# Will this change to a Trainium2 kernel pass its check?

The kernel runs 3 model parts in a row (persimmon, moonl, qwen317) on the 8 cores of one Trainium2 chip. It is written with Tile and Bass and kept as a source tree under src/, which a build step joins into one file. The check builds it, runs it in the instruction-level simulator with the race detector on, and compares the outputs with a reference. The source before the change passes.

## The change

~~~diff
--- a/src/common/exchange.py
+++ b/src/common/exchange.py
@@ -41,6 +41,12 @@
                 masks = [get_cc_xor_peer_info(first + r, r).peer_dma_mask for r in range(1, CORES)]
                 count = sum(engines(m, i).bit_count() for m in masks for i in range(len(pages)))
                 self.call.wait_inc(sem, count, acquire=[page[:] for page, _ in pages])
+    def to_all(self, pages):
+        for page, rows in pages:
+            self.stack_rows(page[:], rows)
+    def store_whole(self, out, pages, tiles):
+        for t, (page, _) in zip(tiles, pages):
+            self.job.sp.dma_start(out[128 * t : 128 * t + 128, :], page[:])
     def store(self, out, pages, tiles):
         for t, (page, rows) in zip(tiles, pages):
             self.job.sp.dma_start(out[128 * t : 128 * t + 16, :], rows)
--- a/src/common/products.py
+++ b/src/common/products.py
@@ -11,15 +11,15 @@
         for k in range(blocks):
             last = pe.matmul(bank.f32[:tokens, :], rows(k), weights(k, cut), start=k == 0, stop=k == blocks - 1)
         full = job.P.tick(last)
+        if ahead:
+            hold(job.dve, full)
+            early = ahead(n, bank.f32)
+            hold(job.act, early)
         if n % 2:
             hold(job.dve, full)
-            if ahead:
-                job.dve.tensor_copy(*ahead(n, bank.f32))
             bank.free = job.V.tick(job.dve.tensor_copy(out[:, cut], bank.f32[:tokens, :]))
         else:
             hold(job.act, full)
-            if ahead:
-                job.act.activation(*ahead(n, bank.f32), Act.Copy)
             bank.free = job.A.tick(job.act.activation(out[:, cut], bank.f32[:tokens, :], Act.Copy))
         marks.append(bank.free)
     return marks, full
--- a/src/ending.py
+++ b/src/ending.py
@@ -29,18 +29,11 @@
             copy()
     x.gather(m.group1[:], own[:])
     with job.section():
-        gate_up.blocks(0, range(0, 2))
-        middle.split_tokens(job, normed)
-        gate_up.blocks(0, range(2, 3))
+        gate_up.blocks(0, range(0, 3))
         summed = middle.sum_rows(job, 2, m.ring(4, 5, 6, 7))
-    x.stack_rows(m.splits[:].rearrange("p j n -> p (j n)"), m.split_rows[16:32].rearrange("p j n -> p (j n)"))
-    with job.section():
         gated = gate_up.blocks(0, range(3, HIDDEN_BLOCKS))
         job.result([m.group0], [gated])
-        arrived = gate_up.blocks(1, range(1))
-        qwen317_plan.load_output(job, [arrived])
-        qwen317_plan.load_values(job, [arrived])
-        gate_up.blocks(1, range(1, 2))
+        gate_up.blocks(1, range(2))
         normed = middle.norm_rows(job, middle.root(job, summed))
         gated = gate_up.blocks(1, range(2, HIDDEN_BLOCKS))
         job.result([m.group1], [gated])
@@ -51,17 +44,26 @@
     x.gather(m.group2[:], own[:])
     down(4, 0, 1)
     with job.section():
-        gate_up.blocks(2, range(1))
-        enter.columns(job, m.recv5, m.splits, m.banks[6])
+        arrived = gate_up.blocks(2, range(1))
+        qwen317_plan.load_values(job, [arrived])
+        qwen317_plan.load_output(job, [arrived])
+        enter.columns(job, m.recv5, m.banks[6])
         gate_up.blocks(2, range(1, 2))
         enter.measure(job, m.banks[7])
-        read = project.project(job, m.banks[5])
+        project.project(job, m.banks[5])
+        tail.rows_out(job, 0, m.ring(6, 7))
+        attend.turn(job, flip_bank)
+        tail.rows_out(job, 1, m.ring(6, 7))
+    tiles, pages = tail.pages(job, (0, 1))
+    x.to_first(pages)
+    with job.tc.If(job.rank < 1):
+        x.store(job.outs[1], pages, tiles)
+    with job.section():
         gated = gate_up.blocks(2, range(2, HIDDEN_BLOCKS))
         job.result([m.group2], [gated])
         job.act.preload_act_table_set("natural_log_exp_and_others")
-        scored = attend.scores(job, m.banks[6], flip_bank)
-        finish.clear(job, [read])
-        softened = attend.soften(job, m.banks[6], scored)
+        scored = attend.scores(job, m.banks[5])
+        softened = attend.soften(job, m.banks[5], scored)
         divided = attend.divide(job, softened)
     down(2)
     with job.section():
@@ -69,23 +71,16 @@
     down(3)
     with job.section():
         mixed = attend.values(job, m.banks[7])
-        tail.rows_out(job, 0, banks)
-        finish.product(job, mixed, m.banks[5])
-    x.gather(m.partials3[:], m.y3[:].rearrange("p (k c) -> p k c", k=1))
+        finish.product(job, mixed, banks)
+    x.stack_rows(m.partials3[:], m.y3[:])
     with job.section():
-        tail.rows_out(job, 1, banks)
-    early = tail.pages(job, (0, 1))
-    x.to_first(early[1])
+        tail.rows_out(job, 2, m.ring(4, 5, 6))
+    tiles, pages = tail.pages(job, (2,))
+    x.to_all(pages)
     with job.section():
-        tail.rows_out(job, 2, banks)
-    late = tail.pages(job, (2,))
-    x.to_first(late[1])
-    with job.section():
-        copies = enter.pick(job, m.recv5, m.splits, banks)
-        finish.tokens(job, copies, m.banks[6])
-        finish.total(job, m.partials3, m.banks[6])
+        copies = enter.pick(job, m.recv5, banks)
+        finish.total(job, m.partials3, copies, m.ring(4, 5, 6, 7))
     with job.tc.If(job.rank < 1):
-        for tiles, pages in (early, late):
-            x.store(job.outs[1], pages, tiles)
+        x.store_whole(job.outs[1], pages, tiles)
         finish.store(job)
 
--- a/src/moonl/attention.py
+++ b/src/moonl/attention.py
@@ -28,10 +28,10 @@
         return self.mem.wo2[:, block, cut]
 def silence_copy(job):
     m = job.mem
-    job.touch(m.wo2, m.odd_flag)
+    job.touch(m.wo2, m.core_flags)
     hold(job.pool, job.wo2_mark, job.flag_mark)
     rows = m.wo2[:, 0, :]
-    job.wo2_ready = job.G.tick(job.pool.tensor_scalar(rows, rows, m.odd_flag[:], None, mybir.AluOpType.mult))
+    job.wo2_ready = job.G.tick(job.pool.tensor_scalar(rows, rows, m.core_flags[:, 0:1], None, mybir.AluOpType.mult))
 def begin(job, marks):
     return Attention(job, View(job, marks))
 
--- a/src/moonl/middle.py
+++ b/src/moonl/middle.py
@@ -43,15 +43,4 @@
     marks, job.normed2_read = flip_rows(job, block, rows, BLOCKS, banks, out, gain, None, normed, keep)
     job.result([out], marks)
     return out
-def split_tokens(job, summed):
-    m, act, dve = job.mem, job.act, job.dve
-    job.touch(m.res21)
-    hold(act, *summed)
-    src = m.res21[:].rearrange("r (p k) -> r k p", k=16)
-    runs = [m.split_rows[:, j, :].rearrange("r (k p) -> r k p", k=16) for j in range(2)]
-    high = job.A.tick(act.activation(runs[0], src, Act.Copy))
-    hold(dve, high)
-    low = job.V.tick(dve.tensor_tensor(runs[1], src, runs[0], Op.subtract))
-    job.tail_marks[1] = [*job.tail_marks[1], low]
-    job.result([m.split_rows], [low])
 
--- a/src/moonl/mlp.py
+++ b/src/moonl/mlp.py
@@ -37,13 +37,17 @@
     m = job.mem
     job.touch(m.hid2T, m.wdn2)
     if tokens is not None:
-        job.touch(tokens)
+        job.touch(tokens, m.res21, m.core_flags)
+        hold(job.dve, job.flag_mark)
     rows = lambda k: m.hid2T[:, k, HIDDEN_PLACES[tile], :]
     weights = lambda k, cut: m.wdn2[:, k, cut]
     last = slice(96, 128)
     def ahead(n, chunk):
         runs = tokens[last, :].rearrange("r (k p) -> r p k", k=16)[:, 32 * n : 32 * n + 32]
-        return runs, chunk[last, :].rearrange("r (p k) -> r p k", k=16)
+        columns = lambda ap: ap.rearrange("r (p k) -> r p k", k=16)
+        owned = columns(m.res21[:, 512 * n : 512 * n + 512])
+        add = job.dve.scalar_tensor_tensor(runs, owned, m.core_flags[:32, 1:2], columns(chunk[last, :]), Op.mult, Op.add)
+        return job.V.tick(add)
     chunks, wait = range(WIDTH // 512), (wait, *job.wdn2_marks)
     return partial_sums(job, banks, rows, HIDDEN_BLOCKS, weights, chunks, out, wait, ahead=None if tokens is None else ahead)
 
--- a/src/moonl/plan.py
+++ b/src/moonl/plan.py
@@ -2,6 +2,7 @@
 import numpy as np
 from src.common import attend
 from src.common.arena import BF16, F32
+from src.qwen317.config import SOURCE
 EIGHT, FOUR = ("core_a", "core_b", "hbm"), ("core_a", "core_b")
 SHARDS = {
     "moonl_w_q": (None, FOUR),
@@ -49,17 +50,15 @@
     put("room3", (128, 8), F32, 210816, (5, 11))
     put("own_angles", (48, 2, 2, 32), BF16, 210848, (1, 7))
     put("angles2", (128, 2, 5, 32), BF16, 211104, (1, 7))
-    put("odd_flag", (128, 1), F32, 211744, (0, 8))
+    put("core_flags", (128, 2), F32, 211744, (0, 10))
     put("qrz", (128, 2, 5, 128), BF16, 122880, (7, 8))
     put("wide_angles", (128, 2, 5, 128), BF16, 176896, (5, 7))
     put("latp", (128, 3, 5, 128), BF16, 173056, (7, 7))
     put("qt", (128, 384), F32, 135424, (7, 7))
     put("qx", (128, 384), F32, 136960, (7, 7))
     put("qraw", (128, 384), BF16, 138496, (7, 7))
-    for name, rows, at in (("00", 32, 77824), ("11", 32, 80896), ("21", 16, 83968), ("20", 48, 87040)):
-        put(f"yrows{name}", (rows, 1536), BF16, at, (11, 11))
-    put("split_rows", (32, 2, 1536), BF16, 98304, (9, 9))
-    put("splits", (128, 2, 1536), BF16, 173056, (9, 11))
+    for name, rows, at in (("00", 32, 173056), ("11", 32, 176128), ("21", 16, 83968), ("20", 48, 87040)):
+        put(f"yrows{name}", (rows, 1536), BF16, at, (10 if name < "2" else 11, 11))
     put("token_rows", (128, 1536), BF16, 43008, (9, 10))
     for t in range(5):
         put(f"leaf{t}", (128, 1536), BF16, {0: 24576, 1: 27648, 4: 30720, 2: 139264, 3: 142336}[t], (10, 11) if t in (0, 1, 4) else (11, 11))
@@ -68,7 +67,7 @@
         put(f"silu{i}", (128, 384), F32, 162816 + 8192 * i, (9, 10))
 def load_projections(job, after):
     m, ins, load = job.mem, job.ins, job.stream.load
-    job.touch(m.wq2, m.wkv, m.wlift, m.angles2, m.own_angles, m.odd_flag)
+    job.touch(m.wq2, m.wkv, m.wlift, m.angles2, m.own_angles, m.core_flags)
     odd = job.rank % 2
     by_block = lambda name: ins[f"moonl_{name}"].rearrange("(k p) c -> p k c", p=128)
     job.wkv_mark = load(m.wkv[:], by_block("w_kv"), after)
@@ -86,8 +85,9 @@
             half, at = t // 3, 16 * (t % 3)
             own = src[bass.ds(job.rank * 16 + 128 * t, 16), :]
             job.angle2_marks.append(load(m.own_angles[at : at + 16, half, j, :], own))
-    flags = job.nc.inline_tensor(np.repeat(np.array([[1.0], [0.0]], np.float32), 128, axis=1), name="odd_flags")
-    job.flag_mark = load(m.odd_flag[:], flags[bass.ds(odd, 1), :].rearrange("o p -> p o"))
+    values = [[1.0 - core % 2, 1.0 if core == SOURCE else 0.0] for core in range(8)]
+    flags = job.nc.inline_tensor(np.repeat(np.array(values, np.float32)[:, None], 128, axis=1), name="core_flags")
+    job.flag_mark = load(m.core_flags[:], flags[bass.ds(job.rank, 1)].rearrange("o p f -> p (o f)"))
 def load_attention(job, after):
     m, odd = job.mem, job.rank % 2
     job.touch(m.wo2)
--- a/src/qwen317/attend.py
+++ b/src/qwen317/attend.py
@@ -8,18 +8,21 @@
     flat = dst.rearrange("p b c -> p (b c)")
     places = bass.AP(tensor=flat.tensor, offset=flat.offset, ap=[flat.ap[0], [34, SEQUENCES], [1, GROUP]])
     return job.dve.tensor_copy(places, src.rearrange("p (b g) -> p b g", g=GROUP))
-def scores(job, bank, flip_bank):
+def turn(job, flip_bank):
     m, pe, dve = job.mem, job.pe, job.dve
-    job.touch(m.qkr3, m.spread_q, m.kcache, m.junk3, m.stats3, m.table16, bank.pair, flip_bank.pair)
+    job.touch(m.qkr3, m.spread_q, m.junk3, m.stats3, m.table16, flip_bank.pair)
     hold(pe, job.qk3_ready, flip_bank.free)
     flipped = job.P.tick(pe.transpose(flip_bank.b16[:, :ROWS], m.qkr3[:, 0, :], job.ident[:ROWS, :ROWS]))
     hold(dve, flipped, job.cleared)
-    flip_bank.free = job.V.tick(spread(job, m.spread_q[:], flip_bank.b16[:, :ROWS]))
+    flip_bank.free = job.spread3_ready = job.V.tick(spread(job, m.spread_q[:], flip_bank.b16[:, :ROWS]))
     hold(dve, job.qk3_ready)
     product = job.V.tick(dve.tensor_tensor(m.junk3[:], m.qkr3[:, 0, :], m.qkr3[:, 1, :], Op.mult))
     hold(dve, product)
     job.new_score = job.V.tick(dve.tensor_reduce(m.stats3[:, 6:7], m.junk3[:], AX.X, Op.add))
-    hold(pe, flip_bank.free, bank.free, *job.key_marks)
+def scores(job, bank):
+    m, pe = job.mem, job.pe
+    job.touch(m.spread_q, m.kcache, bank.pair)
+    hold(pe, job.spread3_ready, bank.free, *job.key_marks)
     for b in range(SEQUENCES):
         last = pe.matmul(bank.f32[:ROWS, :], m.spread_q[:, b, :], m.kcache[:, b, :], start=b == 0, stop=b == SEQUENCES - 1)
     return job.P.tick(last)
@@ -58,7 +61,7 @@
     flip_bank.free = job.pT3_ready = V.tick(dve.tensor_copy(m.pT3[:], flip_bank.b16[:, : ROWS * PAST_BLOCKS]))
 def values(job, bank):
     m, pe = job.mem, job.pe
-    job.touch(m.pT3, m.new3, m.vcache, m.v3, m.spread_o, bank.pair)
+    job.touch(m.pT3, m.new3, m.vcache, m.v3, bank.pair)
     hold(pe, job.pT3_ready, job.new3_ready, bank.free, *job.vcache_marks)
     out = bank.f32[:HEAD, :ROWS]
     pe.matmul(out, m.v3[:], m.new3[:], start=True, stop=False)
@@ -67,7 +70,7 @@
             at = ROWS * j + GROUP * b
             ends = b == SEQUENCES - 1 and j == PAST_BLOCKS - 1
             last = pe.matmul(out[:, GROUP * b : GROUP * b + GROUP], m.vcache[:, b, j, :], m.pT3[:, at : at + GROUP], start=False, stop=ends)
-    hold(job.dve, job.P.tick(last), job.output_cleared)
-    bank.free = job.V.tick(finish.spread(job, out))
+    hold(job.dve, job.P.tick(last))
+    bank.free = finish.heads(job, out)
     return bank.free
 
--- a/src/qwen317/enter.py
+++ b/src/qwen317/enter.py
@@ -2,41 +2,33 @@
 from src.common.norms import inverse_root
 from src.common.order import hold
 from src.common.tables import adder
-from src.qwen317.config import BLOCKS, EPS, GROUP, ROWS, SEQUENCES, SOURCE, WIDTH
+from src.qwen317.config import BLOCKS, EPS, GROUP, ROWS, SEQUENCES, WIDTH
 Op, Act = mybir.AluOpType, mybir.ActivationFunctionType
 RUN = 1536 // BLOCKS
-PIECES = ((slice(0, RUN), RUN), (slice(RUN, 128), 128 - RUN))
 def selections(job):
     m = job.mem
     job.touch(m.twice3, m.ones3, m.table16)
-    chosen = job.ident[:, SEQUENCES * SOURCE : SEQUENCES * SOURCE + SEQUENCES], adder(job, 0, SEQUENCES)
-    for j, columns in enumerate(chosen):
-        twice = m.twice3[:, j, :].rearrange("p (b g) -> p b g", g=GROUP)
-        job.pool.tensor_copy(twice, columns.unsqueeze(2).broadcast_to([128, SEQUENCES, GROUP]))
+    twice = m.twice3[:].rearrange("p (b g) -> p b g", g=GROUP)
+    job.pool.tensor_copy(twice, adder(job, 0, SEQUENCES).unsqueeze(2).broadcast_to([128, SEQUENCES, GROUP]))
     job.pool.memset(m.ones3[:], 1.0)
-def add(job, sources, bank, first=False, last=False):
-    m, pe = job.mem, job.pe
-    for k in range(BLOCKS):
-        for part, n in PIECES:
-            out, cut = bank.f32[part, ROWS * k : ROWS * k + ROWS], slice(RUN * k, RUN * k + n)
-            for j, (rows, which) in enumerate(sources):
-                start, stop = first and k == j == 0, last and k == BLOCKS - 1 and j == len(sources) - 1
-                end = pe.matmul(out, rows[:, cut], m.twice3[:, which, :], start=start, stop=stop)
-    return job.P.tick(end)
-def columns(job, stacked, splits, bank):
+def columns(job, stacked, bank):
     m, pe, act, dve, V = job.mem, job.pe, job.act, job.dve, job.V
     job.touch(m.x3T, m.h3T, m.squares3, m.twice3, m.width_gain3, bank.pair)
     hold(pe, job.turn3_ready, bank.free)
-    add(job, [(splits[:, j], 0) for j in range(2)], bank, first=True)
-    read = add(job, [(stacked, 1)], bank, last=True)
-    job.result([stacked, splits], [read])
+    for k in range(BLOCKS):
+        out, cut = bank.f32[:RUN, ROWS * k : ROWS * k + ROWS], slice(RUN * k, RUN * k + RUN)
+        last = pe.matmul(out, stacked[:, cut], m.twice3[:], start=k == 0, stop=k == BLOCKS - 1)
+    read = job.P.tick(last)
+    job.result([stacked], [read])
+    flat = m.x3T[:].rearrange("p k i -> p (k i)")
     hold(dve, read, *job.small3_marks)
-    flat = m.x3T[:].rearrange("p k i -> p (k i)")
-    bank.free = V.tick(dve.tensor_copy(flat, bank.f32))
+    bank.free = V.tick(dve.tensor_copy(flat[:RUN, :], bank.f32[:RUN, :]))
     hold(dve, bank.free)
+    again = V.tick(dve.tensor_copy(flat[RUN:, :], flat[: 128 - RUN, :]))
+    hold(dve, again)
     gain = m.width_gain3[:].unsqueeze(2).broadcast_to([128, BLOCKS, ROWS])
     job.h3_ready = V.tick(dve.tensor_tensor(m.h3T[:], m.x3T[:], gain, Op.mult))
-    hold(act, bank.free)
+    hold(act, again)
     job.squares3_ready = job.A.tick(act.activation(m.squares3[:], m.x3T[:], Act.Square))
 def measure(job, bank):
     m, pe, dve, V = job.mem, job.pe, job.dve, job.V
@@ -49,7 +41,7 @@
     bank.free = scaled = inverse_root(job, s(1), bank.f32[:ROWS, 0:1], 1.0 / WIDTH, EPS, job.P.tick(last))
     hold(dve, scaled, *job.small3_marks)
     job.pick3_ready = V.tick(dve.tensor_scalar(m.stats3[:, 13:15], m.pick[:, 0:2], s(1), None, Op.mult))
-def pick(job, stacked, splits, banks):
+def pick(job, stacked, banks):
     m, pe, copies = job.mem, job.pe, []
     job.touch(m.x3, m.twice3)
     order = m.x3[:].rearrange("b (p k) -> b k p", k=BLOCKS)
@@ -58,9 +50,7 @@
         job.touch(bank.pair)
         hold(pe, bank.free)
         out = bank.f32[:ROWS, : 4 * RUN]
-        for j in range(2):
-            pe.matmul(out, m.twice3[:, 0, :], splits[:, j, cut], start=j == 0, stop=False)
-        read = job.P.tick(pe.matmul(out, m.twice3[:, 1, :], stacked[:, cut], start=False, stop=True))
+        read = job.P.tick(pe.matmul(out, m.twice3[:], stacked[:, cut], start=True, stop=True))
         dst, src = order[:, 4 * i : 4 * i + 4], out.rearrange("b (k p) -> b k p", p=RUN)
         if i % 2:
             hold(job.act, read)
@@ -69,6 +59,6 @@
             hold(job.dve, read)
             bank.free = job.V.tick(job.dve.tensor_copy(dst, src))
         copies.append(bank.free)
-    job.result([stacked, splits], [read])
+    job.result([stacked], [read])
     return copies
 
--- a/src/qwen317/finish.py
+++ b/src/qwen317/finish.py
@@ -1,48 +1,39 @@
-import concourse.bass as bass
 from concourse import mybir
 from src.common.order import hold
-from src.qwen317.config import GROUP, SEQUENCES
-Op, Act = mybir.AluOpType, mybir.ActivationFunctionType
-PARTS, PART = 8, 256
-def clear(job, after):
-    m, pool = job.mem, job.pool
-    job.touch(m.spread_o)
-    hold(pool, *after)
-    job.output_cleared = job.G.tick(pool.memset(m.spread_o[:], 0.0))
-def spread(job, src):
-    flat = job.mem.spread_o[:].rearrange("p g n c -> p (g n c)")
-    steps = [[128 * PARTS, GROUP], [128 + SEQUENCES, PARTS], [1, SEQUENCES]]
-    places = bass.AP(tensor=flat.tensor, offset=flat.offset, ap=[flat.ap[0], *steps])
-    heads = src.rearrange("p (b g) -> p g b", g=GROUP).unsqueeze(2).broadcast_to([128, GROUP, PARTS, SEQUENCES])
-    return job.dve.tensor_copy(places, heads)
-def product(job, mixed, bank):
-    m, pe = job.mem, job.pe
-    job.touch(m.spread_o, m.wo3, m.y3, bank.pair)
-    hold(pe, mixed, job.wo3_mark, bank.free)
-    out, ends = bank.f32[:, :PART], GROUP * PARTS - 1
-    for g in range(GROUP):
-        for n in range(PARTS):
-            at = g * PARTS + n
-            last = pe.matmul(out, m.spread_o[:, g, n, :], m.wo3[:, g, PART * n : PART * n + PART], start=at == 0, stop=at == ends)
-    hold(job.dve, job.P.tick(last))
-    bank.free = job.V.tick(job.dve.tensor_copy(m.y3[:], out))
-    job.result([m.y3], [bank.free])
-def tokens(job, copies, bank):
-    m, pe = job.mem, job.pe
-    job.touch(m.x3, m.place3, bank.pair)
-    hold(pe, bank.free, job.turn3_ready, *copies)
-    for n in range(PARTS):
-        at = PART * n % 1536
-        pe.matmul(bank.f32[:, :PART], m.place3[:, 112 - 16 * n : 240 - 16 * n], m.x3[:, at : at + PART], start=n == 0, stop=False)
-def total(job, received, bank):
-    m, pe, dve = job.mem, job.pe, job.dve
-    job.touch(m.table16, m.y2, bank.pair)
-    for r in range(8):
-        last = pe.matmul(bank.f32[:, :PART], job.ident, received[:, r, 0, :], start=False, stop=r == 7)
-    read = job.P.tick(last)
-    hold(dve, read)
-    bank.free = job.V.tick(dve.tensor_copy(m.y2[:], bank.f32[:, :PART]))
-    job.result([m.y2, received], [bank.free, read])
+from src.common.products import partial_sums
+from src.common.tables import adder
+from src.qwen317.config import GROUP, SEQUENCES, WIDTH
+Act = mybir.ActivationFunctionType
+CHUNKS = range(WIDTH // 512)
+def heads(job, src):
+    job.touch(job.mem.heads3)
+    return job.V.tick(job.dve.tensor_copy(job.mem.heads3[:], src.rearrange("p (b g) -> p g b", g=GROUP)))
+def product(job, mixed, banks):
+    m = job.mem
+    job.touch(m.heads3, m.wo3, m.y3)
+    rows, weights = (lambda g: m.heads3[:, g, :]), (lambda g, cut: m.wo3[:, g, cut])
+    marks, _ = partial_sums(job, banks, rows, GROUP, weights, CHUNKS, m.y3, (mixed, job.wo3_mark), SEQUENCES)
+    job.result([m.y3], marks)
+def total(job, received, copies, banks):
+    m, pe, used = job.mem, job.pe, [banks.next() for _ in CHUNKS]
+    job.touch(m.x3, m.halves3, m.table16, m.y2, *(b.pair for b in used))
+    hold(pe, job.turn3_ready, *copies)
+    for n, bank in zip(CHUNKS, used):
+        hold(pe, bank.free)
+        at = 512 * n % 1536
+        pe.matmul(bank.f32[:SEQUENCES, :], m.halves3[:], m.x3[:, at : at + 512], start=True, stop=False)
+    marks = []
+    for n, bank in zip(CHUNKS, used):
+        cut, out = slice(512 * n, 512 * n + 512), bank.f32[:SEQUENCES, :]
+        read = job.P.tick(pe.matmul(out, adder(job, 0, SEQUENCES), received[:, cut], start=False, stop=True))
+        if n % 2:
+            hold(job.act, read)
+            bank.free = job.A.tick(job.act.activation(m.y2[:, cut], out, Act.Copy))
+        else:
+            hold(job.dve, read)
+            bank.free = job.V.tick(job.dve.tensor_copy(m.y2[:, cut], out))
+        marks.append(bank.free)
+    job.result([m.y2, received], [*marks, read])
 def store(job):
-    job.sp.dma_start(job.outs[2].rearrange("s (n c) -> n s c", n=PARTS), job.mem.y2[:])
+    job.sp.dma_start(job.outs[2][:, :], job.mem.y2[:])
 
--- a/src/qwen317/plan.py
+++ b/src/qwen317/plan.py
@@ -13,14 +13,14 @@
     put("wq3", (128, 16, 256), BF16, 106496, (9, 10))
     put("wkv3", (128, 2, 16, 128), BF16, 114688, (9, 10))
     put("vcache", (128, 16, 4, 128), BF16, 122880, (9, 11))
-    put("spread_o", (128, 2, 8, 128), BF16, 106496, (11, 11))
-    put("partials3", (128, 8, 1, 256), BF16, 98304, (11, 11))
+    put("heads3", (128, 2, 16), BF16, 106272, (10, 11))
+    put("partials3", (128, 2048), BF16, 98304, (11, 11))
     put("gain3", (32, 2, 128), BF16, 206432, (8, 11))
     put("angles3", (32, 2, 64), BF16, 206944, (8, 11))
     put("turn3", (32, 2, 2, 128), F32, 207200, (8, 11))
-    put("pick", (32, 242), F32, 209248, (8, 11))
+    put("pick", (32, 18), F32, 209248, (8, 11))
     put("width_gain3", (128, 16), BF16, 210240, (8, 11))
-    put("place3", (32, 240), BF16, 172544, (9, 11))
+    put("halves3", (32, 16), BF16, 172544, (9, 11))
     for i, name in enumerate(("x3T", "h3T", "squares3", "spread_q")):
         put(name, (128, 16, 32), BF16, 196608 + 1024 * i, (10, 11))
     for i, name in enumerate(("qk3", "turned3", "crossed3")):
@@ -33,10 +33,10 @@
     put("new3", (32, 32), BF16, 105984, (10, 11))
     put("stats3", (32, 16), F32, 106048, (10, 11))
     put("ones3", (128, 2), BF16, 106112, (9, 11))
-    put("twice3", (128, 2, 32), BF16, 106144, (9, 11))
+    put("twice3", (128, 32), BF16, 106144, (9, 11))
     put("x3", (32, 1536), BF16, 73728, (11, 11))
-    put("y3", (128, 256), BF16, 76800, (11, 11))
-    put("y2", (128, 256), BF16, 77312, (11, 11))
+    put("y3", (16, 2048), BF16, 90112, (11, 11))
+    put("y2", (16, 2048), BF16, 94208, (11, 11))
 def load_keys(job, after):
     m = job.mem
     job.touch(m.kcache)
@@ -67,9 +67,9 @@
         job.small3_marks.append(load(m.gain3[:, j, :], g, after))
     for j, n in enumerate(("cos", "sin")):
         job.small3_marks.append(load(m.angles3[:, j, :], ins[f"qwen317_{n}"].broadcast_to([32, 64]), after))
-    table, rows = np.zeros((32, 242), np.float32), np.arange(32)
+    table, rows = np.zeros((32, 18), np.float32), np.arange(32)
     table[rows, rows % 2] = 1.0
-    table[rows, 2 + 112 + rows // 2] = 0.5
+    table[rows, 2 + rows // 2] = 0.5
     pick = job.nc.inline_tensor(table, name="pick")
     job.small3_marks.append(load(m.pick[:], pick[:, :], after))
 
--- a/src/qwen317/prepare.py
+++ b/src/qwen317/prepare.py
@@ -22,9 +22,9 @@
     return copy
 def tables(job):
     m, pool, G = job.mem, job.pool, job.G
-    job.touch(m.gain3, m.angles3, m.turn3, m.pick, m.place3)
+    job.touch(m.gain3, m.angles3, m.turn3, m.pick, m.halves3)
     hold(pool, *job.small3_marks)
-    pool.tensor_copy(m.place3[:], m.pick[:, 2:])
+    pool.tensor_copy(m.halves3[:], m.pick[:, 2:])
     for j, scale in ((0, SCALE), (1, 1.0)):
         for part, sign in ((0, -scale), (1, scale)):
             to, other = slice(64 * part, 64 * part + 64), slice(64 - 64 * part, 128 - 64 * part)
--- a/src/schedule.py
+++ b/src/schedule.py
@@ -12,7 +12,7 @@
     m = job.mem
     buffers = [m.gathered0, m.gathered1, m.gathered2, m.tokens0, m.tokens1, m.latent0, m.latent1, m.partials3]
     buffers += m.numbered("recv", range(6)) + m.numbered("page", range(6)) + m.numbered("leaf", range(5))
-    buffers += m.numbered("group", range(3)) + [m.splits]
+    buffers += m.numbered("group", range(3))
     def begun(mark):
         persimmon_plan.load_down_rest(job, [mark])
         moonl_plan.load_projections(job, [mark])
~~~

## Review

The diff rewrites part of the ending. What does the old ending do line by line, including where the banks, flip_bank and the down products are set?

~~~text
$ cat -n src/ending.py | sed -n '1,80p'
1	from src.common.warm import keep
2	from src.moonl import middle, mlp, tail
3	from src.moonl.config import HIDDEN_BLOCKS, WIDTH
4	from src.qwen317 import attend, enter, finish, prepare, project
5	from src.qwen317 import plan as qwen317_plan
6	def fillers(job):
7	    job.key_marks = [None] * 8
8	    return [lambda bank, pair=pair: prepare.flip_keys(job, pair, bank) for pair in range(8)]
9	def run(job, attended, left):
10	    m, x = job.mem, job.exchange
11	    banks, sum_banks, flip_bank = m.ring(0, 1, 2, 3), m.ring(6, 7), m.banks[4]
12	    gate_up = mlp.GateUp(job)
13	    def down(*tiles):
14	        for t in tiles:
15	            out = job.send_rows()
16	            with job.section():
17	                copies, _ = mlp.down(job, t, out, banks, gate_up.ready, m.token_rows if t == 4 else None)
18	                job.result([out, m.token_rows] if t == 4 else [out], copies)
19	            if t == 4:
20	                x.stack_rows(m.recv5[:, :WIDTH], m.token_rows[112:128, :])
21	            x.scatter(getattr(m, f"recv{t}")[:, :WIDTH], out[:, :WIDTH])
22	    with job.section():
23	        normed = middle.norm_rows(job, middle.sum_rows(job, 1, sum_banks))
24	        copies = [fill(m.banks[i % 4]) for i, fill in enumerate(left)]
25	        keep(job, m.banks[7], 4)
26	        qwen317_plan.load_weights(job, [job.P.last()])
27	        own = middle.flip(job, 1, normed, m.banks[4:6])
28	        for copy in copies:
29	            copy()
30	    x.gather(m.group1[:], own[:])
31	    with job.section():
32	        gate_up.blocks(0, range(0, 2))
33	        middle.split_tokens(job, normed)
34	        gate_up.blocks(0, range(2, 3))
35	        summed = middle.sum_rows(job, 2, m.ring(4, 5, 6, 7))
36	    x.stack_rows(m.splits[:].rearrange("p j n -> p (j n)"), m.split_rows[16:32].rearrange("p j n -> p (j n)"))
37	    with job.section():
38	        gated = gate_up.blocks(0, range(3, HIDDEN_BLOCKS))
39	        job.result([m.group0], [gated])
40	        arrived = gate_up.blocks(1, range(1))
41	        qwen317_plan.load_output(job, [arrived])
42	        qwen317_plan.load_values(job, [arrived])
43	        gate_up.blocks(1, range(1, 2))
44	        normed = middle.norm_rows(job, middle.root(job, summed))
45	        gated = gate_up.blocks(1, range(2, HIDDEN_BLOCKS))
46	        job.result([m.group1], [gated])
47	        own = middle.flip(job, 2, normed, m.banks[4:6])
48	        enter.selections(job)
49	        prepare.tables(job)
50	        prepare.clear(job, [job.V.last()])
51	    x.gather(m.group2[:], own[:])
52	    down(4, 0, 1)
53	    with job.section():
54	        gate_up.blocks(2, range(1))
55	        enter.columns(job, m.recv5, m.splits, m.banks[6])
56	        gate_up.blocks(2, range(1, 2))
57	        enter.measure(job, m.banks[7])
58	        read = project.project(job, m.banks[5])
59	        gated = gate_up.blocks(2, range(2, HIDDEN_BLOCKS))
60	        job.result([m.group2], [gated])
61	        job.act.preload_act_table_set("natural_log_exp_and_others")
62	        scored = attend.scores(job, m.banks[6], flip_bank)
63	        finish.clear(job, [read])
64	        softened = attend.soften(job, m.banks[6], scored)
65	        divided = attend.divide(job, softened)
66	    down(2)
67	    with job.section():
68	        attend.flip_weights(job, flip_bank, divided)
69	    down(3)
70	    with job.section():
71	        mixed = attend.values(job, m.banks[7])
72	        tail.rows_out(job, 0, banks)
73	        finish.product(job, mixed, m.banks[5])
74	    x.gather(m.partials3[:], m.y3[:].rearrange("p (k c) -> p k c", k=1))
75	    with job.section():
76	        tail.rows_out(job, 1, banks)
77	    early = tail.pages(job, (0, 1))
78	    x.to_first(early[1])
79	    with job.section():
80	        tail.rows_out(job, 2, banks)
~~~

The diff adds to_all and store_whole beside stack_rows and to_first. How does the exchange class count its semaphores, and which masks does it send to?

~~~text
$ cat -n src/common/exchange.py | sed -n '1,80p'
1	from contextlib import contextmanager
2	from concourse import mybir
3	from concourse.replica_groups import get_cc_xor_peer_info
4	CORES = 8
5	ALL = [list(range(CORES))]
6	def engines(mask, i):
7	    able = [1 << e for e in range(16) if mask >> e & 1]
8	    at = 2 * i % len(able)
9	    return able[at] | able[at + 1]
10	class Exchange:
11	    def __init__(self, job):
12	        self.job, self.call, self.used = job, None, 0
13	    @contextmanager
14	    def block(self, buffers, sends):
15	        with self.job.tc.collective(replica_groups=ALL, sems=sends, shared_outs=buffers) as self.call:
16	            self.used = 0
17	            yield
18	    def send(self, dst, src, **pattern):
19	        sem = self.call.sems[self.used]
20	        self.used += 1
21	        count = self.call.remote_dma_broadcast_einops(dst, src, remote_sem=sem, **pattern)
22	        self.call.wait_inc(sem, count, acquire=[dst])
23	    def scatter(self, dst, src):
24	        self.send(dst, src, rearrange="R (S i) n -> S (R i) n")
25	    def gather(self, dst, src):
26	        self.send(dst, src, repeat="R p k i -> S p R k i")
27	    def stack_rows(self, dst, src):
28	        self.send(dst, src, repeat="R p n -> S (R p) n")
29	    def to_first(self, pages):
30	        sem = self.call.sems[self.used]
31	        self.used += 1
32	        for arm in self.job.tc.SwitchCoreId([mybir.EngineType.Pool], n=128):
33	            rank = arm.logical % CORES
34	            first = arm.logical - rank
35	            if rank:
36	                peer = get_cc_xor_peer_info(arm.logical, rank)
37	                for i, (page, rows) in enumerate(pages):
38	                    to = dict(pid=peer.peer_pid, routing_id=peer.peer_routing_id, dma_engine_mask=engines(peer.peer_dma_mask, i))
39	                    self.call.remote_dma(page[16 * rank : 16 * rank + 16, :], rows, remote_sem=sem, **to)
40	            else:
41	                masks = [get_cc_xor_peer_info(first + r, r).peer_dma_mask for r in range(1, CORES)]
42	                count = sum(engines(m, i).bit_count() for m in masks for i in range(len(pages)))
43	                self.call.wait_inc(sem, count, acquire=[page[:] for page, _ in pages])
44	    def store(self, out, pages, tiles):
45	        for t, (page, rows) in zip(tiles, pages):
46	            self.job.sp.dma_start(out[128 * t : 128 * t + 16, :], rows)
47	            self.job.sp.dma_start(out[128 * t + 16 : 128 * t + 128, :], page[16:, :])
~~~

The change moves yrows00 and yrows11 to 173056 and 176128 and gives core_flags life (0, 10). Which other moonl tiles hold those bytes, and in which phases?

~~~text
$ cat -n src/moonl/plan.py | sed -n '1,80p'
1	import concourse.bass as bass
2	import numpy as np
3	from src.common import attend
4	from src.common.arena import BF16, F32
5	EIGHT, FOUR = ("core_a", "core_b", "hbm"), ("core_a", "core_b")
6	SHARDS = {
7	    "moonl_w_q": (None, FOUR),
8	    "moonl_w_lift": (None, FOUR),
9	    "moonl_w_o": (FOUR, None),
10	    "moonl_w_gate": (None, EIGHT),
11	    "moonl_w_up": (None, EIGHT),
12	    "moonl_w_down": (EIGHT, None),
13	}
14	VECTORS = [f"moonl_{n}" for n in ("g_a", "g_c", "g_m")]
15	def place(mem):
16	    put = mem.place
17	    put("tokens0", (128, 8, 12, 48), BF16, 24576, (5, 7))
18	    put("tokens1", (128, 8, 12, 32), BF16, 33792, (5, 7))
19	    put("group0", (128, 8, 12, 32), BF16, 24576, (8, 9))
20	    put("group1", (128, 8, 12, 16), BF16, 30720, (8, 9))
21	    put("group2", (128, 8, 12, 32), BF16, 33792, (8, 9))
22	    put("latent0", (128, 8, 4, 48), BF16, 39936, (5, 7))
23	    put("latent1", (128, 8, 4, 32), BF16, 43008, (5, 7))
24	    put("v2", (128, 5, 256), BF16, 45056, (7, 8))
25	    put("krT", (128, 5, 128), BF16, 47616, (7, 8))
26	    put("wq2", (128, 12, 384), BF16, 49152, (4, 7))
27	    put("wkv", (128, 12, 448), BF16, 58368, (4, 7))
28	    put("wlift", (128, 3, 512), BF16, 69120, (4, 7))
29	    put("wgu", (128, 12, 1024), BF16, 73728, (5, 10))
30	    put("wo2", (128, 2, 1536), BF16, 98304, (5, 8))
31	    put("wdn2", (128, 4, 1536), BF16, 139264, (8, 10))
32	    put("qnT", (128, 2, 5, 128), BF16, 151552, (7, 8))
33	    put("knT", (128, 2, 5, 128), BF16, 154112, (7, 8))
34	    put("hid2T", (128, 4, 5, 128), BF16, 151552, (9, 10))
35	    put("res20", (48, 1536), F32, 156672, (8, 11))
36	    put("res21", (32, 1536), F32, 164864, (8, 11))
37	    attend.place(mem, "m_", 173056, (8, 8))
38	    put("own0", (128, 12, 48), BF16, 193536, (5, 7))
39	    put("ownlat0", (128, 4, 48), BF16, 194688, (5, 7))
40	    put("own1", (128, 12, 32), BF16, 195072, (5, 7))
41	    put("ownlat1", (128, 4, 32), BF16, 195840, (5, 7))
42	    put("owngroup0", (128, 12, 32), BF16, 193536, (8, 10))
43	    put("owngroup1", (128, 12, 16), BF16, 194304, (8, 10))
44	    put("owngroup2", (128, 12, 32), BF16, 194688, (8, 10))
45	    put("entry_normed", (48, 1536), BF16, 156672, (6, 7))
46	    put("middle_normed", (48, 1536), BF16, 39936, (8, 9))
47	    put("lat32", (48, 128), F32, 104448, (5, 7))
48	    put("latn", (48, 512), BF16, 104960, (5, 7))
49	    put("room3", (128, 8), F32, 210816, (5, 11))
50	    put("own_angles", (48, 2, 2, 32), BF16, 210848, (1, 7))
51	    put("angles2", (128, 2, 5, 32), BF16, 211104, (1, 7))
52	    put("odd_flag", (128, 1), F32, 211744, (0, 8))
53	    put("qrz", (128, 2, 5, 128), BF16, 122880, (7, 8))
54	    put("wide_angles", (128, 2, 5, 128), BF16, 176896, (5, 7))
55	    put("latp", (128, 3, 5, 128), BF16, 173056, (7, 7))
56	    put("qt", (128, 384), F32, 135424, (7, 7))
57	    put("qx", (128, 384), F32, 136960, (7, 7))
58	    put("qraw", (128, 384), BF16, 138496, (7, 7))
59	    for name, rows, at in (("00", 32, 77824), ("11", 32, 80896), ("21", 16, 83968), ("20", 48, 87040)):
60	        put(f"yrows{name}", (rows, 1536), BF16, at, (11, 11))
61	    put("split_rows", (32, 2, 1536), BF16, 98304, (9, 9))
62	    put("splits", (128, 2, 1536), BF16, 173056, (9, 11))
63	    put("token_rows", (128, 1536), BF16, 43008, (9, 10))
64	    for t in range(5):
65	        put(f"leaf{t}", (128, 1536), BF16, {0: 24576, 1: 27648, 4: 30720, 2: 139264, 3: 142336}[t], (10, 11) if t in (0, 1, 4) else (11, 11))
66	    for i in range(2):
67	        put(f"turn2_{i}", (128, 5, 128), F32, 125440 + 2560 * i, (7, 7))
68	        put(f"silu{i}", (128, 384), F32, 162816 + 8192 * i, (9, 10))
69	def load_projections(job, after):
70	    m, ins, load = job.mem, job.ins, job.stream.load
71	    job.touch(m.wq2, m.wkv, m.wlift, m.angles2, m.own_angles, m.odd_flag)
72	    odd = job.rank % 2
73	    by_block = lambda name: ins[f"moonl_{name}"].rearrange("(k p) c -> p k c", p=128)
74	    job.wkv_mark = load(m.wkv[:], by_block("w_kv"), after)
75	    job.wq2_marks = []
76	    for h in range(2):
77	        for first, width, at in ((0, 128, 128 * h), (128, 64, 256 + 64 * h)):
78	            src = by_block("w_q")[:, :, bass.ds(odd * 192 + (192 * h + first), width)]
79	            job.wq2_marks.append(load(m.wq2[:, :, at : at + width], src, after))
80	    job.wlift_mark = load(m.wlift[:], by_block("w_lift")[:, :, bass.ds(odd * 256, 512)], after)
~~~

Tile lifetimes in the plans are phase pairs. How does the arena enforce placement, and does it assert overlaps between tiles of overlapping phases?

~~~text
$ cat -n src/common/arena.py | sed -n '1,35p'
1	from concourse import mybir
2	from src.common.order import Ring
3	F32, BF16 = mybir.dt.float32, mybir.dt.bfloat16
4	SIZE = {F32: 4, BF16: 2}
5	BASE = 16512
6	BYTES = 212736
7	class Bank:
8	    def __init__(self, pair, half):
9	        self.pair = pair
10	        self.f32 = pair[:, 512 * half : 512 * half + 512]
11	        self.b16 = self.f32.bitcast(BF16)
12	        self.free = None
13	class Arena:
14	    def __init__(self, nc):
15	        self.nc, self.placed, self.mem = nc, [], {}
16	        self.slab = nc.alloc_sbuf_tensor("slab", [128, BYTES], mybir.dt.uint8)
17	        self.pairs = [nc.alloc_psum_tensor(f"pair{i}", [128, 1024], F32) for i in range(4)]
18	        self.banks = [Bank(self.pairs[i // 2], i % 2) for i in range(8)]
19	    def place(self, name, shape, dtype, at, phases):
20	        size = SIZE[dtype]
21	        for n in shape[1:]:
22	            size *= n
23	        assert at % 32 == 0 and at + size <= BYTES, (name, at, size)
24	        for other, lo, hi, first, last in self.placed:
25	            apart = at >= hi or lo >= at + size or phases[0] > last or first > phases[1]
26	            assert apart, f"{name} at {at}+{size} meets {other} at {lo}..{hi}"
27	        self.placed.append((name, at, at + size, *phases))
28	        self.mem[name] = self.nc.alloc_sbuf_tensor_at(name, list(shape), dtype, offset=BASE + at)
29	        return self.mem[name]
30	    def __getattr__(self, name):
31	        return self.__dict__["mem"][name]
32	    def numbered(self, name, numbers):
33	        return [self.mem[f"{name}{i}"] for i in numbers]
34	    def ring(self, *numbers):
35	        return Ring(self.banks[i] for i in numbers)
~~~

partial_sums now holds DVE on full before the early add and ACT on the add's tick. How does the whole function order the banks, the output and the wait argument?

~~~text
$ cat -n src/common/products.py | sed -n '1,25p'
1	from concourse import mybir
2	from src.common.order import hold
3	Act = mybir.ActivationFunctionType
4	def partial_sums(job, banks, rows, blocks, weights, chunks, out, wait=(), tokens=128, ahead=None):
5	    pe, marks = job.pe, []
6	    hold(pe, *wait)
7	    for n in chunks:
8	        bank, cut = banks.next(), slice(512 * n, 512 * n + 512)
9	        job.touch(bank.pair)
10	        hold(pe, bank.free)
11	        for k in range(blocks):
12	            last = pe.matmul(bank.f32[:tokens, :], rows(k), weights(k, cut), start=k == 0, stop=k == blocks - 1)
13	        full = job.P.tick(last)
14	        if n % 2:
15	            hold(job.dve, full)
16	            if ahead:
17	                job.dve.tensor_copy(*ahead(n, bank.f32))
18	            bank.free = job.V.tick(job.dve.tensor_copy(out[:, cut], bank.f32[:tokens, :]))
19	        else:
20	            hold(job.act, full)
21	            if ahead:
22	                job.act.activation(*ahead(n, bank.f32), Act.Copy)
23	            bank.free = job.A.tick(job.act.activation(out[:, cut], bank.f32[:tokens, :], Act.Copy))
24	        marks.append(bank.free)
25	    return marks, full
~~~

The add in mlp.down now reads res21 in the place of the split of sum rows. Where does middle write res21 and free it?

~~~text
$ cat -n src/moonl/middle.py | sed -n '1,56p'
1	from concourse import mybir
2	from src.common.flip import flip_rows
3	from src.common.fold import fold
4	from src.common.norms import inverse_root
5	from src.common.order import hold
6	from src.common.tables import all_columns
7	from src.moonl import enter
8	from src.moonl.config import BLOCKS, EPS, WIDTH
9	Op, Act = mybir.AluOpType, mybir.ActivationFunctionType
10	PIECES = (((0, (0, 1), slice(0, 32)),), ((1, (1,), slice(0, 32)),), ((1, (0,), slice(0, 16)), (0, (2,), slice(32, 48))))
11	FLIPPED = ((32, slice(None)), (32, slice(1, 2)), (48, slice(0, 3, 2)))
12	def sum_rows(job, group, banks):
13	    m, summed = job.mem, []
14	    for half, tiles, part in PIECES[group]:
15	        x, res = getattr(m, f"rows{half}"), getattr(m, f"res2{half}")
16	        received = [getattr(m, f"recv{3 * half + j}") for j in tiles]
17	        job.touch(x, res)
18	        hold(job.dve, *job.tail_marks[half])
19	        places = [(j, r[:, :WIDTH]) for j, r in zip(tiles, received)]
20	        marks, read = fold(job, places, part.stop, range(WIDTH // 512), banks, x, res, None, part.start)
21	        job.result(received, [read])
22	        if group == 2:
23	            measured = enter.mean_square(job, part, res, marks)
24	        else:
25	            measured = enter.measure(job, part, res, marks, m.middle_normed)
26	        summed.append((part, res, measured))
27	    return summed
28	def root(job, summed):
29	    both = job.mem.room3[:48, :]
30	    job.touch(job.mem.room3)
31	    job.act.preload_act_table_set("natural_log_exp_and_others")
32	    measured = inverse_root(job, both[:, 1:2], both[:, 0:1], 1.0, EPS, summed[-1][2])
33	    return [(part, res, measured) for part, res, _ in summed]
34	def norm_rows(job, summed):
35	    job.touch(*(res for _, res, _ in summed))
36	    return [enter.scale(job, part, res, measured, job.mem.middle_normed) for part, res, measured in summed]
37	def flip(job, group, normed, banks):
38	    m, (rows, keep) = job.mem, FLIPPED[group]
39	    out = getattr(m, f"owngroup{group}")
40	    job.touch(m.middle_normed, m.vec_cols)
41	    block = lambda k: m.middle_normed[:rows, 128 * k : 128 * k + 128]
42	    gain = all_columns(job, "moonl_g_m", BLOCKS)
43	    marks, job.normed2_read = flip_rows(job, block, rows, BLOCKS, banks, out, gain, None, normed, keep)
44	    job.result([out], marks)
45	    return out
46	def split_tokens(job, summed):
47	    m, act, dve = job.mem, job.act, job.dve
48	    job.touch(m.res21)
49	    hold(act, *summed)
50	    src = m.res21[:].rearrange("r (p k) -> r k p", k=16)
51	    runs = [m.split_rows[:, j, :].rearrange("r (k p) -> r k p", k=16) for j in range(2)]
52	    high = job.A.tick(act.activation(runs[0], src, Act.Copy))
53	    hold(dve, high)
54	    low = job.V.tick(dve.tensor_tensor(runs[1], src, runs[0], Op.subtract))
55	    job.tail_marks[1] = [*job.tail_marks[1], low]
56	    job.result([m.split_rows], [low])
~~~

The down product of tile 4 now adds res21 with core_flags. How does the mlp gate, place and multiply its hidden blocks?

~~~text
$ cat -n src/moonl/mlp.py | sed -n '1,48p'
1	from concourse import mybir
2	from src.common.order import Ring, Slot, hold
3	from src.common.products import partial_sums
4	from src.moonl.config import BLOCKS, GROUPS, HIDDEN_BLOCKS, HIDDEN_PLACES, WIDTH
5	Op, Act = mybir.AluOpType, mybir.ActivationFunctionType
6	class GateUp:
7	    def __init__(self, job):
8	        m = job.mem
9	        self.job, self.banks = job, m.ring(0, 1, 2, 3)
10	        self.silus = Ring([Slot(m.silu0), Slot(m.silu1)])
11	    def blocks(self, group, which):
12	        job, m, pe, act, dve = self.job, self.job.mem, self.job.pe, self.job.act, self.job.dve
13	        tokens, tiles = getattr(m, f"group{group}"), GROUPS[group]
14	        width, first = 128 * len(tiles), HIDDEN_PLACES[tiles[0]]
15	        job.touch(m.wgu, m.hid2T, tokens)
16	        hold(pe, *job.wgu_marks)
17	        for h in which:
18	            slot, fulls, banks = self.silus.next(), [], [self.banks.next() for _ in range(2)]
19	            for j, bank in enumerate(banks):
20	                job.touch(bank.pair, slot.t)
21	                hold(pe, bank.free)
22	                for k in range(BLOCKS):
23	                    w = m.wgu[:, k, 512 * j + 128 * h : 512 * j + 128 * h + 128]
24	                    last = pe.matmul(bank.f32[:, :width], w, tokens[:, :, k, :], start=k == 0, stop=k == BLOCKS - 1)
25	                fulls.append(job.P.tick(last))
26	            hold(act, fulls[0], slot.free)
27	            banks[0].free = job.A.tick(act.activation(slot.t[:, :width], banks[0].f32[:, :width], Act.Silu))
28	            hold(dve, fulls[1], banks[0].free)
29	            order = dict(r=8, t=len(tiles))
30	            out = m.hid2T[:, h, first : first + len(tiles), :].rearrange("p t (r i) -> p r t i", r=8)
31	            gate = slot.t[:, :width].rearrange("p (r t i) -> p r t i", **order)
32	            up = banks[1].f32[:, :width].rearrange("p (r t i) -> p r t i", **order)
33	            banks[1].free = slot.free = job.V.tick(dve.tensor_tensor(out, gate, up, Op.mult))
34	        self.ready = slot.free
35	        return fulls[1]
36	def down(job, tile, out, banks, wait, tokens=None):
37	    m = job.mem
38	    job.touch(m.hid2T, m.wdn2)
39	    if tokens is not None:
40	        job.touch(tokens)
41	    rows = lambda k: m.hid2T[:, k, HIDDEN_PLACES[tile], :]
42	    weights = lambda k, cut: m.wdn2[:, k, cut]
43	    last = slice(96, 128)
44	    def ahead(n, chunk):
45	        runs = tokens[last, :].rearrange("r (k p) -> r p k", k=16)[:, 32 * n : 32 * n + 32]
46	        return runs, chunk[last, :].rearrange("r (p k) -> r p k", k=16)
47	    chunks, wait = range(WIDTH // 512), (wait, *job.wdn2_marks)
48	    return partial_sums(job, banks, rows, HIDDEN_BLOCKS, weights, chunks, out, wait, ahead=None if tokens is None else ahead)
~~~

The printed middle file shows that the dropped split_tokens put its DVE mark low into tail_marks[1], which sum_rows holds. The hazards are the res21 overwrite without low, the placement of core_flags, bank reuse and the sends. Which engine writes in fold?

~~~text
$ cat -n src/common/fold.py | sed -n '1,28p'
1	from concourse import mybir
2	from src.common.order import hold
3	from src.common.tables import adder
4	Op, Act = mybir.AluOpType, mybir.ActivationFunctionType
5	def fold(job, received, rows, chunks, banks, base, out, bias=None, first_row=0, by_act=None, later=None):
6	    pe, dve, marks, part = job.pe, job.dve, [], slice(first_row, rows)
7	    job.touch(job.mem.table16)
8	    for n in chunks:
9	        bank, cut = banks.next(), slice(512 * n, 512 * n + 512)
10	        job.touch(bank.pair)
11	        hold(pe, bank.free)
12	        if bias:
13	            pe.matmul(bank.f32[:rows, :], bias[0][:, :rows], bias[1][:, cut], start=True, stop=False)
14	        if by_act:
15	            pe.matmul(bank.f32[:rows, :], by_act[0], by_act[1][:, cut], start=not bias, stop=False)
16	        for at, (j, tile) in enumerate(received):
17	            first, ends = not (bias or by_act) and at == 0, at == len(received) - 1
18	            last = pe.matmul(bank.f32[:rows, :], adder(job, j, rows), tile[:, cut], start=first, stop=ends)
19	        full = job.P.tick(last)
20	        def take(bank=bank, cut=cut, full=full):
21	            hold(job.act if by_act else dve, full)
22	            if by_act:
23	                bank.free = job.A.tick(job.act.activation(out[part, cut], bank.f32[part, :], Act.Copy))
24	            else:
25	                bank.free = job.V.tick(dve.tensor_tensor(out[part, cut], bank.f32[part, :], base[part, cut], Op.add))
26	            marks.append(bank.free)
27	        take() if later is None else later.append(take)
28	    return marks, full
~~~

The printed sum_rows measures and norm_rows scales res21 through enter. Which engines read res21 there, and what marks do they return, which decides the overwrite hazard in sum_rows of group 2?

~~~text
$ cat -n src/moonl/enter.py | sed -n '1,77p'
1	from concourse import mybir
2	from src.common.flip import flip_rows
3	from src.common.norms import inverse_root, part_stats
4	from src.common.order import hold
5	from src.common.tables import all_columns, column
6	from src.moonl.config import BLOCKS, EPS, LATENT, LATENT_BLOCKS, WIDTH, rows
7	Op, Act = mybir.AluOpType, mybir.ActivationFunctionType
8	def mean_square(job, part, src, wait):
9	    dve, V, room, src = job.dve, job.V, job.mem.room, src[part, :]
10	    room = room[part, :]
11	    job.touch(job.mem.room, job.mem.room3)
12	    hold(dve, *wait)
13	    last = part_stats(job, [(i, src[:, 512 * i : 512 * i + 512]) for i in range(WIDTH // 512)], room)
14	    hold(dve, last)
15	    last = V.tick(dve.bn_aggr(room[:, 24:26], room[:, : 6 * (WIDTH // 512)]))
16	    hold(dve, last)
17	    out = job.mem.room3[part, 0:1]
18	    return V.tick(dve.scalar_tensor_tensor(out, room[:, 24:25], room[:, 24:25], room[:, 25:26], Op.mult, Op.add))
19	def measure(job, part, src, wait, normed):
20	    room, src, out = job.mem.room3, src[part, :], normed[part, :]
21	    job.touch(normed, room)
22	    hold(job.act, *wait, job.normed2_read)
23	    squared = job.A.tick(job.act.activation(out, src, Act.Square, accum_out=room[part, 0:1]))
24	    return inverse_root(job, room[part, 1:2], room[part, 0:1], 1.0 / WIDTH, EPS, squared, part.start)
25	def scale(job, part, src, measured, normed):
26	    job.touch(normed, job.mem.room3)
27	    hold(job.dve, measured)
28	    scales = job.mem.room3[part, 1:2]
29	    return job.V.tick(job.dve.tensor_scalar(normed[part, :], src[part, :], scales, None, Op.mult))
30	def norm(job, part, src, wait, normed):
31	    return scale(job, part, src, measure(job, part, src, wait, normed), normed)
32	def flip(job, half, normed, ready, gain, banks):
33	    m, n = job.mem, rows(half)
34	    out = getattr(m, f"own{half}")
35	    job.touch(normed, m.vec_cols)
36	    block = lambda k: normed[:n, 128 * k : 128 * k + 128]
37	    marks, job.normed2_read = flip_rows(job, block, n, BLOCKS, banks, out, all_columns(job, gain, BLOCKS), None, (ready,))
38	    job.result([out], marks)
39	    return out, marks
40	def latent(job, half, own, flipped, bank):
41	    m, n, pe, act, dve = job.mem, rows(half), job.pe, job.act, job.dve
42	    lat, room, spin = m.latn, m.room3, m.lat32
43	    job.touch(own, m.wkv, lat, room, spin, m.own_angles, bank.pair)
44	    hold(pe, *flipped, job.wkv_mark, bank.free)
45	    for k in range(BLOCKS):
46	        last = pe.matmul(bank.f32[:n, :448], own[:, k, :], m.wkv[:, k, :], start=k == 0, stop=k == BLOCKS - 1)
47	    full = job.P.tick(last)
48	    hold(act, full, job.latn_read)
49	    squared = job.A.tick(act.activation(lat[:n, :LATENT], bank.f32[:n, :LATENT], Act.Square, accum_out=room[:n, 2:3]))
50	    scaled = inverse_root(job, room[:n, 3:4], room[:n, 2:3], 1.0 / LATENT, EPS, squared)
51	    hold(dve, scaled, *job.angle2_marks)
52	    dve.tensor_scalar(lat[:n, :LATENT], bank.f32[:n, :LATENT], room[:n, 3:4], None, Op.mult)
53	    cos, sin = m.own_angles[:n, half, 0, :], m.own_angles[:n, half, 1, :]
54	    lo, hi = bank.f32[:n, LATENT : LATENT + 32], bank.f32[:n, LATENT + 32 : LATENT + 64]
55	    for i, (a, b) in enumerate(((lo, cos), (hi, sin), (hi, cos), (lo, sin))):
56	        bank.free = job.V.tick(dve.tensor_tensor(spin[:n, 32 * i : 32 * i + 32], a, b, Op.mult))
57	    hold(dve, bank.free)
58	    for copy in range(2):
59	        at = LATENT + 64 * copy
60	        dve.tensor_tensor(lat[:n, at : at + 32], spin[:n, 0:32], spin[:n, 32:64], Op.subtract)
61	        ready = job.V.tick(dve.tensor_tensor(lat[:n, at + 32 : at + 64], spin[:n, 64:96], spin[:n, 96:128], Op.add))
62	    return ready
63	def flip_latent(job, half, ready, flip_bank):
64	    m, n, pe, act = job.mem, rows(half), job.pe, job.act
65	    out, lat = getattr(m, f"ownlat{half}"), m.latn
66	    job.touch(lat, m.table16, m.vec_cols, flip_bank.pair)
67	    hold(pe, ready, flip_bank.free)
68	    for k in range(LATENT_BLOCKS + 1):
69	        piece = flip_bank.b16[:, n * k : n * k + n]
70	        last = pe.transpose(piece, lat[:n, 128 * k : 128 * k + 128], job.ident[:n, :n])
71	    job.latn_read = job.P.tick(last)
72	    hold(act, job.latn_read)
73	    for k in range(LATENT_BLOCKS):
74	        act.activation(out[:, k, :], flip_bank.b16[:, n * k : n * k + n], Act.Copy, scale=column(job, "moonl_g_c", k))
75	    flip_bank.free = job.A.tick(act.activation(out[:, 3, :], flip_bank.b16[:, 3 * n : 4 * n], Act.Copy))
76	    job.result([out], [flip_bank.free])
77	    return out
~~~

Fold shows DVE writing res21 after a hold on full and scale shows DVE reading it after measured; between them middle line 43 hands scale's ticks to flip_rows, which holds PE on them, so the overwrite keeps its order without low. What does persimmon place near 173056 to 179200, 106272 and 211748?

~~~text
$ cat -n src/persimmon/plan.py | sed -n '1,80p'
1	import concourse.bass as bass
2	from src.common import attend
3	from src.common.arena import BF16, F32
4	EIGHT = ("core_a", "core_b", "hbm")
5	SHARDS = {
6	    **{f"persimmon_w_{n}": (None, EIGHT) for n in ("q", "k", "v", "up")},
7	    **{f"persimmon_b_{n}": (EIGHT,) for n in ("q", "k", "v", "up")},
8	    **{f"persimmon_w_{n}": (EIGHT, None) for n in ("o", "down")},
9	}
10	VECTORS = [f"persimmon_{n}" for n in ("g_m", "b_m", "b_up")]
11	def place(mem):
12	    put = mem.place
13	    for t in range(3):
14	        put(f"input{t}", (128, 2048), BF16, 4096 * t, (0, 0))
15	    put("first1", (128, 8, 16, 48), BF16, 12288, (0, 0))
16	    put("gathered0", (128, 8, 16, 32), BF16, 24576, (1, 4))
17	    put("gathered1", (128, 8, 16, 16), BF16, 32768, (1, 4))
18	    put("gathered2", (128, 8, 16, 48), BF16, 36864, (1, 4))
19	    put("hT", (128, 16, 768), BF16, 24576, (0, 0))
20	    for i in range(6):
21	        put(f"recv{i}", (128, 2048), BF16, 4096 * i, (1, 11))
22	    put("wqkv", (128, 3, 16, 256), BF16, 49152, (0, 0))
23	    put("wup", (128, 16, 1024), BF16, 73728, (0, 4))
24	    put("wdn0", (128, 2, 2048), BF16, 106496, (3, 6))
25	    put("wdn1", (128, 6, 2048), BF16, 114688, (0, 6))
26	    put("qz", (128, 4, 768), BF16, 106496, (0, 2))
27	    put("wo", (128, 2, 2048), BF16, 139264, (0, 2))
28	    put("kT", (128, 2, 768), BF16, 147456, (1, 2))
29	    put("v", (128, 6, 256), BF16, 153600, (0, 2))
30	    put("hidT", (128, 8, 6, 128), BF16, 139264, (3, 6))
31	    for i in range(2):
32	        put(f"qk{i}", (128, 8, 64), F32, 156672 + 2048 * i, (0, 0))
33	        put(f"turned{i}", (128, 8, 64), F32, 160768 + 2048 * i, (0, 0))
34	        put(f"squares{i}", (128, 8, 64), F32, 164864 + 2048 * i, (0, 0))
35	        put(f"crossed{i}", (128, 8, 32), F32, 168960 + 1024 * i, (0, 0))
36	        put(f"qkr{i}", (128, 512), BF16, 171008 + 1024 * i, (0, 0))
37	        put(f"qk_sums{i}", (128, 16), F32, 180288 + 64 * i, (0, 1))
38	    put("turn_a", (128, 6, 2, 64), F32, 206432, (0.5, 0.5))
39	    put("turn_b", (128, 6, 2, 32), F32, 193536, (0.5, 0.5))
40	    put("angles", (128, 2, 6, 16), BF16, 177792, (0, 0))
41	    put("head_gain", (128, 2, 64), F32, 183744, (0, 0))
42	    put("small_rows", (1, 896), BF16, 184256, (0, 0))
43	    put("norm_cols16", (128, 2, 16), BF16, 179968, (0, 0))
44	    put("norm_cols", (128, 2, 16), F32, 180032, (0, 0))
45	    put("qkv_bias", (128, 768), BF16, 190976, (0.5, 0.5))
46	    put("room_b", (128, 32), F32, 180416, (0, 0))
47	    put("first_room", (128, 11, 48), F32, 186304, (0, 0))
48	    put("normed1", (48, 2048), BF16, 173056, (0, 0))
49	    put("table32", (128, 608), F32, 181248, (0, 0))
50	    put("vec_rows", (128, 128), BF16, 186048, (0, 0))
51	    put("flip_room", (128, 11, 48), F32, 53248, (1, 3))
52	    put("base0", (49, 2048), BF16, 49152, (1, 2))
53	    put("res0", (48, 2048), F32, 156672, (1, 5))
54	    put("res1", (48, 2048), F32, 164864, (1, 7))
55	    for i in range(2):
56	        put(f"relu{i}", (128, 384), F32, 151552 + 1536 * i, (3, 4))
57	    attend.place(mem, "p_", 173056, (1, 2))
58	    for i in range(3):
59	        put(f"send{i}", (128, 2048), BF16, 181248 + 4096 * i, (1, 10))
60	    put("firstT1", (128, 16, 48), BF16, 195072, (0, 0))
61	    put("flipped0", (128, 16, 32), BF16, 193536, (1, 4))
62	    put("flipped1", (128, 16, 16), BF16, 194560, (1, 4))
63	    put("flipped2", (128, 16, 48), BF16, 195072, (1, 4))
64	    put("rows0", (48, 2048), BF16, 196608, (0, 9))
65	    put("rows1", (48, 2048), BF16, 200704, (0, 9))
66	    for t in range(6):
67	        put(f"page{t}", (128, 2048), BF16, 106496 + 4096 * t if t < 4 else 139264 + 4096 * (t - 4), (7, 7))
68	    put("table16", (128, 608), BF16, 204800, (0, 11))
69	    put("vec_cols", (128, 128), F32, 212032, (0, 11))
70	    put("bias_rows", (33, 2048), BF16, 206432, (1, 7))
71	    put("ones", (33, 128), BF16, 211776, (0, 7))
72	    put("room", (128, 32), F32, 210528, (0, 11))
73	    put("room2", (128, 32), F32, 210656, (0, 11))
74	    put("eps", (128, 2), F32, 210784, (0, 11))
75	def load_tile(job, t):
76	    x = getattr(job.mem, f"input{t}")
77	    job.touch(x)
78	    job.x_marks.append(job.stream.load(x[:], job.ins["persimmon_x"][128 * t : 128 * t + 128, :]))
79	def load_norm_columns(job, batch):
80	    m, ins = job.mem, job.ins
~~~

core_flags ends before persimmon's ones at 211776. The scores stage moves from bank 6 to bank 5 and turn is split off. Where does attend free its banks, and which marks do soften, divide and values use?

~~~text
$ cat -n src/qwen317/attend.py | sed -n '1,72p'
1	import concourse.bass as bass
2	from concourse import mybir
3	from src.common.order import hold
4	from src.qwen317 import finish
5	from src.qwen317.config import GROUP, HEAD, PAST, PAST_BLOCKS, ROWS, SEQUENCES
6	Op, Act, AX = mybir.AluOpType, mybir.ActivationFunctionType, mybir.AxisListType
7	def spread(job, dst, src):
8	    flat = dst.rearrange("p b c -> p (b c)")
9	    places = bass.AP(tensor=flat.tensor, offset=flat.offset, ap=[flat.ap[0], [34, SEQUENCES], [1, GROUP]])
10	    return job.dve.tensor_copy(places, src.rearrange("p (b g) -> p b g", g=GROUP))
11	def scores(job, bank, flip_bank):
12	    m, pe, dve = job.mem, job.pe, job.dve
13	    job.touch(m.qkr3, m.spread_q, m.kcache, m.junk3, m.stats3, m.table16, bank.pair, flip_bank.pair)
14	    hold(pe, job.qk3_ready, flip_bank.free)
15	    flipped = job.P.tick(pe.transpose(flip_bank.b16[:, :ROWS], m.qkr3[:, 0, :], job.ident[:ROWS, :ROWS]))
16	    hold(dve, flipped, job.cleared)
17	    flip_bank.free = job.V.tick(spread(job, m.spread_q[:], flip_bank.b16[:, :ROWS]))
18	    hold(dve, job.qk3_ready)
19	    product = job.V.tick(dve.tensor_tensor(m.junk3[:], m.qkr3[:, 0, :], m.qkr3[:, 1, :], Op.mult))
20	    hold(dve, product)
21	    job.new_score = job.V.tick(dve.tensor_reduce(m.stats3[:, 6:7], m.junk3[:], AX.X, Op.add))
22	    hold(pe, flip_bank.free, bank.free, *job.key_marks)
23	    for b in range(SEQUENCES):
24	        last = pe.matmul(bank.f32[:ROWS, :], m.spread_q[:, b, :], m.kcache[:, b, :], start=b == 0, stop=b == SEQUENCES - 1)
25	    return job.P.tick(last)
26	def soften(job, bank, scored):
27	    m, act, dve, V = job.mem, job.act, job.dve, job.V
28	    s = lambda i: m.stats3[:, i : i + 1]
29	    job.touch(m.p3, m.stats3)
30	    hold(dve, scored, job.new_score)
31	    last = V.tick(dve.tensor_reduce(s(7), bank.f32[:ROWS, :], AX.X, Op.max))
32	    hold(dve, last)
33	    last = V.tick(dve.tensor_scalar(s(8), s(7), s(6), -1.0, Op.max, Op.mult))
34	    hold(act, last)
35	    bank.free = job.A.tick(act.activation(m.p3[:], bank.f32[:ROWS, :], Act.Exp, bias=s(8), accum_out=s(9)))
36	    new = job.A.tick(act.activation(s(10), s(6), Act.Exp, bias=s(8)))
37	    hold(dve, new)
38	    last = V.tick(dve.tensor_tensor(s(11), s(9), s(10), Op.add))
39	    hold(dve, last)
40	    job.inverse3 = V.tick(dve.reciprocal(s(12), s(11)))
41	    return new
42	def divide(job, softened):
43	    m, dve, V = job.mem, job.dve, job.V
44	    job.touch(m.p3, m.new3, m.stats3, m.table16)
45	    hold(dve, softened, job.inverse3)
46	    s = lambda i: m.stats3[:, i : i + 1]
47	    divided = V.tick(dve.tensor_scalar(m.p3[:], m.p3[:], s(12), None, Op.mult))
48	    job.new3_ready = V.tick(dve.tensor_scalar(m.new3[:], job.ident[:ROWS, :ROWS], s(10), s(12), Op.mult, Op.mult))
49	    return divided
50	def flip_weights(job, flip_bank, divided):
51	    m, pe, dve, V = job.mem, job.pe, job.dve, job.V
52	    job.touch(m.p3, m.pT3, m.table16, flip_bank.pair)
53	    hold(pe, divided, flip_bank.free)
54	    for j in range(PAST_BLOCKS):
55	        piece = flip_bank.b16[:, ROWS * j : ROWS * j + ROWS]
56	        last = pe.transpose(piece, m.p3[:, 128 * j : 128 * j + 128], job.ident[:ROWS, :ROWS])
57	    hold(dve, job.P.tick(last))
58	    flip_bank.free = job.pT3_ready = V.tick(dve.tensor_copy(m.pT3[:], flip_bank.b16[:, : ROWS * PAST_BLOCKS]))
59	def values(job, bank):
60	    m, pe = job.mem, job.pe
61	    job.touch(m.pT3, m.new3, m.vcache, m.v3, m.spread_o, bank.pair)
62	    hold(pe, job.pT3_ready, job.new3_ready, bank.free, *job.vcache_marks)
63	    out = bank.f32[:HEAD, :ROWS]
64	    pe.matmul(out, m.v3[:], m.new3[:], start=True, stop=False)
65	    for b in range(SEQUENCES):
66	        for j in range(PAST_BLOCKS):
67	            at = ROWS * j + GROUP * b
68	            ends = b == SEQUENCES - 1 and j == PAST_BLOCKS - 1
69	            last = pe.matmul(out[:, GROUP * b : GROUP * b + GROUP], m.vcache[:, b, j, :], m.pT3[:, at : at + GROUP], start=False, stop=ends)
70	    hold(job.dve, job.P.tick(last), job.output_cleared)
71	    bank.free = job.V.tick(finish.spread(job, out))
72	    return bank.free
~~~

In attend, soften frees bank 5 by an ACT tick. The scores stage is now the next user of bank 5 after project, with two tails, a send, a store and gate_up blocks between them. Which read of bank 5 in project is last, and which mark becomes bank.free and qk3_ready?

~~~text
$ cat -n src/qwen317/project.py | sed -n '1,36p'
1	from concourse import mybir
2	from src.common.norms import inverse_root
3	from src.common.order import hold
4	from src.qwen317.config import BLOCKS, EPS, HEAD, ROWS
5	Op, Act = mybir.AluOpType, mybir.ActivationFunctionType
6	def project(job, bank):
7	    m, pe, act, dve, V = job.mem, job.pe, job.act, job.dve, job.V
8	    job.touch(m.h3T, m.wq3, m.wkv3, m.qk3, m.v3, m.turned3, m.crossed3, m.junk3, m.qkr3, m.stats3, m.turn3, bank.pair)
9	    hold(pe, job.h3_ready, bank.free, *job.wqkv3_marks)
10	    out = bank.f32[:ROWS, :]
11	    for k in range(BLOCKS):
12	        pe.matmul(out[:, :256], m.h3T[:, k, :], m.wq3[:, k, :], start=k == 0, stop=False)
13	        last = pe.matmul(out[:, 256:], m.h3T[:, k, :], m.wkv3[:, :, k, :], start=False, stop=k == BLOCKS - 1)
14	    full = job.P.tick(last)
15	    q, k = m.qk3[:, 0, :], m.qk3[:, 1, :]
16	    hold(dve, full, job.pick3_ready)
17	    first = V.tick(dve.tensor_scalar(q, out[:, :HEAD], m.stats3[:, 13:14], None, Op.mult))
18	    dve.tensor_scalar(k, out[:, 256:384], m.stats3[:, 1:2], None, Op.mult)
19	    dve.tensor_scalar(m.v3[:], out[:, 384:], m.stats3[:, 1:2], None, Op.mult)
20	    hold(dve, first)
21	    bank.free = V.tick(dve.scalar_tensor_tensor(q, out[:, HEAD:256], m.stats3[:, 14:15], q, Op.mult, Op.add))
22	    hold(act, bank.free)
23	    for j, x in enumerate((q, k)):
24	        squared = job.A.tick(act.activation(m.junk3[:], x, Act.Square, accum_out=m.stats3[:, 2 + j : 3 + j]))
25	        hold(act, squared)
26	    scaled = inverse_root(job, m.stats3[:, 4:6], m.stats3[:, 2:4], 1.0 / HEAD, EPS, squared)
27	    hold(dve, bank.free, job.turn3_ready)
28	    dve.tensor_tensor(m.turned3[:], m.qk3[:], m.turn3[:, 0], Op.mult)
29	    dve.tensor_tensor(m.crossed3[:, :, :64], m.qk3[:, :, 64:], m.turn3[:, 1, :, :64], Op.mult)
30	    last = V.tick(dve.tensor_tensor(m.crossed3[:, :, 64:], m.qk3[:, :, :64], m.turn3[:, 1, :, 64:], Op.mult))
31	    hold(dve, last)
32	    last = V.tick(dve.tensor_tensor(m.turned3[:], m.turned3[:], m.crossed3[:], Op.add))
33	    hold(dve, last, scaled)
34	    spread = m.stats3[:, 4:6].unsqueeze(2).broadcast_to([ROWS, 2, HEAD])
35	    job.qk3_ready = V.tick(dve.tensor_tensor(m.qkr3[:], m.turned3[:], spread, Op.mult))
36	    return full
~~~

Project line 21 frees bank 5 by a DVE tick. The merge of o and f in the flags load stays open beside BF16 rounding. Does the changed kernel pass?

## Verdict

1. The change folds core SOURCE's residual into token_rows, broadcasts partials3, leaf2 and leaf3, and runs two tails and their store earlier.
2. res21: low left tail_marks, but scale waited for measure, flip_rows holds PE on scale's tick, and fold line 21 holds DVE on a later PE tick before line 25 writes. The new add waits for full, whose PE work waits for gate_up.ready, a later DVE tick. Rows 16 to 31 are spared by group 2's slice 0 to 16, and match chunk rows 112 to 127.
3. Banks: products orders ACT after the add; soften line 35 and project line 21 free bank 5; fold line 11 holds each bank.
4. Bytes: core_flags ends at 211752, before ones at 211776; yrows00 and yrows11 take the dropped splits' 6144 bytes; y3 and y2 fill 90112 to 98304 after wgu. leaf0, leaf1 and leaf4 follow every core's down(4, 0, 1), hence its group0 and group1 reads; leaf2 and leaf3 follow down(3).
5. Sends: one stack, one gather and two to_first become one to_first and three stacks: four either way.
6. Open: BF16 rounding of the residual against an unseen tolerance, and merging the size-1 axis o with f. Both likely hold. The rounding weighs most; x3 was BF16 already, so it likely passes.

Forecast: passes.

## The check

~~~text
tile_stack_persimmon_moonl_qwen317.py: 43 modules, 2321 lines
Relative error of output 0 in the simulator: 3.856e-03
Relative error of output 1 in the simulator: 5.331e-03
Relative error of output 2 in the simulator: 5.366e-03
1 passed
~~~

## What the pass rests on

The run passed with errors of 3.856e-03, 5.331e-03 and 5.366e-03; BF16 rounding and the merge of o and f did not fail it. Does the kernel fail without the ACT hold on early?

In partial_sums, chunks 0 and 2 hand out an ACT tick as their mark, while the DVE add reads the same bank and writes token_rows. The ACT hold on early makes that tick follow the add. Without it, the section's result for down(4) can be given before the add of chunk 2 is done, so the send of token_rows rows 112 to 127 into recv5 is not ordered with the DVE write, and the next matmul into that bank is likewise not ordered with the DVE read.

~~~diff
--- a/src/common/products.py
+++ b/src/common/products.py
@@ -14,7 +14,7 @@
         if ahead:
             hold(job.dve, full)
             early = ahead(n, bank.f32)
-            hold(job.act, early)
+            pass
         if n % 2:
             hold(job.dve, full)
             bank.free = job.V.tick(job.dve.tensor_copy(out[:, cut], bank.f32[:tokens, :]))
~~~

The build should succeed and the run should stop with a data race, RaceCondition, likely on token_rows between the DVE add of chunk 2 and the send into recv5, or on a bank that the add reads.

~~~text
tile_stack_persimmon_moonl_qwen317.py: 43 modules, 2321 lines
E   concourse.bass_interp.WorkerRaceCondition: Worker process crashed during simulation: 1 (exit code 1), 2 (exit code 1), 3 (exit code 1), 4 (exit code 1), 5 (exit code 1), 6 (exit code 1), 7 (exit code 1), 8 (exit code 1)
E   Worker 1 raised bass_rust.PsumBankConflict: PSUM bank conflict (core 0): DVE READ(pair0) and the earlier Activation READ(pair0) both use PSUM bank 0, partitions 96-127, and nothing orders them: the earlier instruction is Activation instruction #302 and engine DVE is only synchronized with Activation instructions through #297. Two engines may not access one 2048-byte PSUM bank within the same 32-partition quadrant at the same time, reads included and whether or not their bytes overlap (here partitions 0-127 on Activation and 96-127 on DVE): the bank is one single-ported RAM per partition and the hardware does not arbitrate. On trn2 the NEFF runs to completion and NRT reports TRAINIUM_NC_ERROR_TYPE_PSUM_COLLISION (NRT_EXEC_COMPLETED_WITH_ERR, code 1004), a colliding read can return corrupted data and a colliding Activation or DVE write is mostly dropped; measured for every pairing of a PE write, an Activation read or write and a DVE read or write in one block, clean across quadrants and across banks. Order the two with a semaphore wait, or put them on different banks. (neuron-cc's 
E   Prior Instruction I-5046 : ACT Activation wait:S[DMAHW0_88]>=16 out=[dt.bfloat16@timed_kernel/send2_159_set:[[2048, 128], [1, 512]]] in=[dt.float32@pair0_set:[[1024, 128], [1, 512]], 0, 1, 0] func=ActivationFunctionType.Copy  update:S[act_count]++1 layer=timed_kernel
E   Current Instruction I-5044 : DVE TensorScalarPtr wait:S[DMAHW0_88]>=16 out=[dt.bfloat16@timed_kernel/token_rows_231_set+147456:[[1536, 32], [1, 32], [96, 16]]] in=[dt.float32@timed_kernel/res21_198_set:[[1536, 32], [1, 512]], dt.float32@timed_kernel/core_flags_220_set+1:[[2, 32], [1, 1]], dt.float32@pair0_set+98304:[[1024, 32], [1, 512]]] op0=AluOpType.mult reverse0=False op1=AluOpType.add reverse1=False apply_transpose=False is_tensor_scalar_addr=False is_scalar_tensor_tensor=True is_tensor_tensor_scan=False negate_second_output=False  update:S[dve_count]++1 layer=timed_kernel
E   Prior READ AP: PhysicalAccessPattern(ap=[[1024, 128], [1, 512]], offset=0, dtype=dt.float32, dynamic_ap_info=None, memref='pair0', memsetref='pair0_set', shape_register=None, bass_ap=None)
E   Current READ AP: PhysicalAccessPattern(ap=[[1024, 32], [1, 512]], offset=98304, dtype=dt.float32, dynamic_ap_info=None, memref='pair0', memsetref='pair0_set', shape_register=None, bass_ap=None)
E   Prior Instruction Traceback:
E     File "test_sim_stack_persimmon_moonl_qwen317.py", line 1161, in test_tile_stack_persimmon_moonl_qwen317
E       _rtest()
E     File "test_sim_stack_persimmon_moonl_qwen317.py", line 867, in test_tile_stack_persimmon_moonl_qwen317
E       _ret = tile_stack_persimmon_moonl_qwen317_kernel(tc, ins, outs)
E     File "src/main.py:9, in tile_stack_persimmon_moonl_qwen317_kernel
E       schedule__run(common_job__Job(tc, ins, outs))
E     File "src/schedule.py:29, in schedule__run
E       ending__run(job, units.read, fillers)
E     File "src/ending.py:45, in ending__run
E       down(4, 0, 1)
E     File "src/ending.py:17, in down
E       copies, _ = moonl_mlp__down(job, t, out, banks, gate_up.ready, m.token_rows if t == 4 else None)
E     File "src/moonl/mlp.py:52, in moonl_mlp__down
E       return common_products__partial_sums(job, banks, rows, moonl_config__HIDDEN_BLOCKS, weights, chunks, out, wait, ahead=None if tokens is None else ahead)
E     File "src/common/products.py:23, in common_products__partial_sums
E       bank.free = job.A.tick(job.act.activation(out[:, cut], bank.f32[:tokens, :], common_products__Act.Copy))
E   Current Instruction Traceback:
E     File "test_sim_stack_persimmon_moonl_qwen317.py", line 1161, in test_tile_stack_persimmon_moonl_qwen317
E       _rtest()
E     File "test_sim_stack_persimmon_moonl_qwen317.py", line 867, in test_tile_stack_persimmon_moonl_qwen317
E       _ret = tile_stack_persimmon_moonl_qwen317_kernel(tc, ins, outs)
E     File "src/main.py:9, in tile_stack_persimmon_moonl_qwen317_kernel
E       schedule__run(common_job__Job(tc, ins, outs))
E     File "src/schedule.py:29, in schedule__run
E       ending__run(job, units.read, fillers)
E     File "src/ending.py:45, in ending__run
E       down(4, 0, 1)
E     File "src/ending.py:17, in down
E       copies, _ = moonl_mlp__down(job, t, out, banks, gate_up.ready, m.token_rows if t == 4 else None)
E     File "src/moonl/mlp.py:52, in moonl_mlp__down
E       return common_products__partial_sums(job, banks, rows, moonl_config__HIDDEN_BLOCKS, weights, chunks, out, wait, ahead=None if tokens is None else ahead)
E     File "src/common/products.py:16, in common_products__partial_sums
E       early = ahead(n, bank.f32)
E     File "src/moonl/mlp.py:49, in ahead
E       add = job.dve.scalar_tensor_tensor(runs, owned, m.core_flags[:32, 1:2], columns(chunk[last, :]), moonl_mlp__Op.mult, moonl_mlp__Op.add)
E   (The other workers' errors are in this exception's `raised`, and on stderr.)
1 failed
~~~

## Why

In partial_sums (src/common/products.py), the DVE add that writes token_rows reads the same PSUM bank as the copy into the send tile. For chunks 0 and 2 that copy runs on ACT, and hold(job.act, early) makes it wait for the add's dve_count tick. With that hold the check passed; without it the run stopped with PsumBankConflict, as nothing ordered the two reads of pair0, bank 0, partitions 96-127. The runs do not isolate chunk 2, the token_rows send, res21 or the moved tails.

The try's analysis left out the reported pair: it named the send and the next matmul, not the ACT copy's read.

In these runs, a chunk's two reads of one bank failed on DVE and ACT with no wait between them, and held on one engine or with ACT waiting for DVE.

Read before the verdict: src/ending.py:1-80, src/common/exchange.py:1-80, src/moonl/plan.py:1-80, src/common/arena.py:1-35, src/common/products.py:1-25, src/moonl/middle.py:1-56, src/moonl/mlp.py:1-48, src/common/fold.py:1-28, src/moonl/enter.py:1-77, src/persimmon/plan.py:1-80, src/qwen317/attend.py:1-72, src/qwen317/project.py:1-36.
